# Will this change to a Trainium2 kernel pass its check?

The kernel runs 3 model parts in a row (pythia410, gru, glmedge) on the 8 cores of one Trainium2 chip. It is written with Tile and Bass and kept as a source tree under src/, which a build step joins into one file. The check builds it, runs it in the instruction-level simulator with the race detector on, and compares the outputs with a reference. The source before the change passes.

## The change

~~~diff
--- a/src/common/consts.py
+++ b/src/common/consts.py
@@ -1,6 +1,6 @@
 from src.common.names import ALU, BF16, F32, FAR, P
 def table():
-    return [("ident", (P, P), BF16), ("ones", (P, P), BF16), ("avg", (P, P), BF16), ("mask", (P, 2, P), BF16), ("power", (P, 1), F32)]
+    return [("ident", (P, P), BF16), ("ones", (P, P), BF16), ("avg", (P, P), BF16), ("mask", (P, 2, P), BF16), ("power", (P, 1), F32), ("ident32", (P, P), F32)]
 def make(L, k):
     pool = L.pool
     g = pool.eng
--- a/src/common/norms.py
+++ b/src/common/norms.py
@@ -1,6 +1,20 @@
-from src.common.names import ALU
-def rsqrt(dve, pool, out, v, eps, power):
-    read = dve.mark(dve.eng.tensor_scalar(out, v, eps, None, op0=ALU.add))
-    pool.wait(read)
-    return read, pool.mark(pool.eng.tensor_tensor(out, out, power.to_broadcast(list(out.shape)), op=ALU.pow))
+from src.common.names import ALU, P
+from src.common.pe import chain
+def power(L, k, col, v, eps):
+    dve, pool, n = L.dve, L.pool, v.shape[0]
+    a = dve.mark(dve.eng.tensor_scalar(col, v, eps, None, op0=ALU.add))
+    pool.wait(k.ready, a)
+    return pool.mark(pool.eng.tensor_tensor(col, col, k.power[0:n, :], op=ALU.pow))
+def inverse_root(L, k, ring, tiles, n, eps, col):
+    pe, blocks = L.pe, [(at, min(P, n - at)) for at in range(0, n, P)]
+    bank, done = ring.take(pe), []
+    for j, (at, rows) in enumerate(blocks):
+        v = bank.f32(2)[0:rows, j:j + 1]
+        L.dve.wait(pe.mark(chain(pe, v, [(t[:, at:at + rows], k.avg[:, 0:1]) for t in tiles])))
+        done.append(power(L, k, col[0:rows, j:j + 1], v, eps))
+    yield 0.3
+    pe.wait(*done, k.wide_in)
+    for j, (at, rows) in enumerate(blocks):
+        ins = pe.eng.matmul(bank.f32(n)[:, at:at + rows], col[0:rows, j:j + 1].to_broadcast([rows, P]), k.ident32[0:rows, 0:rows], start=True, stop=True)
+    return bank, pe.mark(ins)
 
--- a/src/glmedge/attend.py
+++ b/src/glmedge/attend.py
@@ -21,9 +21,9 @@
     yield 0.7
     m.s = bank = ring.take(pe)
     s = bank.t[0:BG, 0:257]
-    pe.wait(a, pr)
+    pe.wait(a, pr, k.wide_in)
     for j in range(2):
-        pe.eng.transpose(s[:, j * P:(j + 1) * P], m.sT[:, j, :], m.ident32[:])
+        pe.eng.transpose(s[:, j * P:(j + 1) * P], m.sT[:, j, :], k.ident32[:])
     m.s_in = pe.mark(pe.eng.matmul(s[:, 256:257], m.pr[:].rearrange("p b g -> p (b g)"), m.one[:], start=True, stop=True))
     yield 0.7
 def soft(L, m, k, ring):
--- a/src/glmedge/plan.py
+++ b/src/glmedge/plan.py
@@ -4,9 +4,9 @@
 BG = B * G
 def early():
     return [("wkv", (P, KT, 256), BF16), ("kT", (P, B, 2, P), BF16), ("vc", (P, B, 2, P), BF16), ("kc", (P, 2, 4, 2, P), BF16, (0, 3)), ("csb", (P, 2), BF16),
-            ("csf", (P, 2), F32), ("swap", (P, 64, 2), BF16), ("rt", (P, P), BF16), ("sel", (BG, B), BF16), ("one", (P, 1), F32), ("ident32", (P, P), F32),
+            ("csf", (P, 2), F32), ("swap", (P, 64, 2), BF16), ("rt", (P, P), BF16), ("sel", (BG, B), BF16), ("one", (P, 1), F32),
             ("yg", (P, CORES, 48), BF16), ("y", (P, CORES, B), BF16), ("sqy", (P, CORES, B), BF16), ("h", (P, KT, B), BF16),
-            ("rs", (P, B), F32), ("qkv", (P, 6, B), BF16), ("qT", (P, B, G), BF16), ("kn", (P, B), BF16), ("vn", (B, P), BF16),
+            ("rs", (P, 2), F32), ("root", (P, B), F32), ("qkv", (P, 6, B), BF16), ("qT", (P, B, G), BF16), ("kn", (P, B), BF16), ("vn", (B, P), BF16),
             ("pr", (P, B, G), F32), ("mx", (BG, 2), F32), ("den", (BG, 2), F32),
             ("pn", (BG, B), BF16), ("pT", (P, 2, BG), BF16), ("pnT", (B, BG), BF16),
             ("mixb", (P, G, B), BF16), ("y2T", (P, 2, 48), BF16)]
--- a/src/glmedge/prepare.py
+++ b/src/glmedge/prepare.py
@@ -17,7 +17,6 @@
     dve = L.dve
     e = dve.eng
     dve.wait(*m.cs_in, m.swap_in, k.ready)
-    e.tensor_copy(m.ident32[:], k.ident[:])
     a = dve.mark(e.tensor_copy(m.csf[:], m.csb[:]))
     dve.wait(a)
     a = dve.mark(e.tensor_scalar(m.rt[:], m.swap[:].rearrange("p i r -> p (i r)"), m.csf[:, 1:2], None, op0=ALU.mult))
--- a/src/glmedge/project.py
+++ b/src/glmedge/project.py
@@ -1,5 +1,5 @@
 from src.common.names import ALU, BF16, CORES, P, bass
-from src.common.norms import rsqrt
+from src.common.norms import inverse_root
 from src.common.pe import chain
 from src.glmedge.config import B, EPS, G, KT
 def rms(L, m, v, k, ring, pid, yg_in):
@@ -12,13 +12,12 @@
     for i in range(2):
         ins = dve.eng.tensor_tensor(m.h[:, 8 * i:8 * i + 8, :], m.y[:], v.f32("e_g_a", 8 * i, 8).unsqueeze(2).to_broadcast([P, 8, B]), op=ALU.mult)
     m.h_in = dve.mark(ins)
-    bank = ring.take(pe)
     pe.wait(a)
-    a = pe.mark(chain(pe, bank.f32(B), [(k.avg[:], m.sqy[:, i, :]) for i in range(CORES)]))
-    dve.wait(a)
-    read, m.rs_in = rsqrt(dve, L.pool, m.rs[:], bank.f32(B), EPS, k.power[:])
-    bank.free = (read,)
-    yield 0.3
+    root, r = yield from inverse_root(L, k, ring, [m.sqy[:, i, :] for i in range(CORES)], B, EPS, m.rs)
+    act.wait(r)
+    m.root_in = act.mark(act.eng.copy(m.root[:], root.f32(B)))
+    root.free = (m.root_in,)
+    yield 0.1
 def project(L, m, ring):
     pe, dve = L.pe, L.dve
     bank = ring.take(pe)
@@ -28,8 +27,8 @@
         pe.wait(m.h_in, *(m.wkv_in if c > 3 else m.wq_in))
         a = pe.mark(chain(pe, out[:, c, :], [(w[:, i, :], m.h[:, i, :]) for i in range(KT)]))
         yield 0.45
-    dve.wait(a, m.rs_in)
-    m.qkv_in = dve.mark(dve.eng.tensor_tensor(m.qkv[:], out, m.rs[:].unsqueeze(1).to_broadcast([P, 6, B]), op=ALU.mult))
+    dve.wait(a, m.root_in)
+    m.qkv_in = dve.mark(dve.eng.tensor_tensor(m.qkv[:], out, m.root[:].unsqueeze(1).to_broadcast([P, 6, B]), op=ALU.mult))
     bank.free = (m.qkv_in,)
     yield 0.0
 def rotate(L, m, k, ring):
--- a/src/gru/mlp.py
+++ b/src/gru/mlp.py
@@ -1,5 +1,5 @@
 from src.common.names import ACT, ALU, P
-from src.common.norms import rsqrt
+from src.common.norms import inverse_root
 from src.common.pe import chain, turn
 from src.gru.config import B, EPS, KT
 def project(L, m, v, ring, X, odd, s0, s1):
@@ -7,7 +7,7 @@
     bank = ring.take(pe)
     pe.wait(m.h_in[s1], *m.wo_in)
     done = pe.mark(chain(pe, bank.f32(s1 - s0, B), [(m.wo[:, i, :], m.hT[:, s0 + 1:s1 + 1, i, :]) for i in range(KT)]))
-    x, x1 = odd.rearrange("p c t -> p (c t)")[:, cols], m.rs[:, 0, 0:n]
+    x, x1 = odd.rearrange("p c t -> p (c t)")[:, cols], m.x1[:, 0:n]
     dve.wait(done, v.ready)
     a = dve.mark(dve.eng.scalar_tensor_tensor(m.x1h[:, cols], bank.f32(n), v.f32("g_b_o"), x, op0=ALU.add, op1=ALU.add))
     b = dve.mark(dve.eng.scalar_tensor_tensor(x1, bank.f32(n), v.f32("g_b_o"), x, op0=ALU.add, op1=ALU.add))
@@ -39,21 +39,20 @@
         ins = chain(pe, out[:, u, :], [(m.wup[:, i, u * P:(u + 1) * P], m.cc[:, i, 0:n]) for i in range(KT)])
     done = pe.mark(ins)
     yield 16 * (0.004 + n * 0.00047)
-    other = ring.take(pe)
     pe.wait(m.sq_in)
-    a = pe.mark(chain(pe, other.f32(n), [(k.avg[:], m.sq[:, i, 0:n]) for i in range(KT)]))
-    dve.wait(a)
-    read, r = rsqrt(dve, L.pool, m.rs[:, 1, 0:n], other.f32(n), EPS, k.power[:])
-    other.free = (read,)
+    root, r = yield from inverse_root(L, k, ring, [m.sq[:, i, :] for i in range(KT)], n, EPS, m.rs)
+    act.wait(r, m.x1_in[s0])
+    r = act.mark(act.eng.copy(m.x1[:, 0:n], root.f32(n)))
+    root.free = (r,)
     dve.wait(r, done)
-    a = dve.mark(dve.eng.tensor_tensor(out, out, m.rs[:, 1, 0:n].unsqueeze(1).to_broadcast([P, 2, n]), op=ALU.mult))
+    a = dve.mark(dve.eng.tensor_tensor(out, out, m.x1[:, 0:n].unsqueeze(1).to_broadcast([P, 2, n]), op=ALU.mult))
     act.wait(a, m.hid_sent)
     for u in range(2):
         ins = act.eng.activation(m.hid[:, u * n:u * n + n], out[:, u, :], ACT.Relu, bias=m.bup[:, u:u + 1])
     a = act.mark(ins)
     bank.free = (a,)
     m.hg_in, m.hid_sent = X.hid.gather(m.hg[:, :, 0:2 * n], m.hid[:, 0:2 * n], "R p x -> S p R x", a)
-    yield 8 * (0.004 + n * 0.00047)
+    yield n * 0.0022
 def narrow(L, m, k, ring, X, Q, y1d, s0, s1):
     pe, act, n = L.pe, L.act, (s1 - s0) * B
     blocks = [(at, min(P, n - at)) for at in range(0, n, P)]
--- a/src/gru/plan.py
+++ b/src/gru/plan.py
@@ -7,7 +7,7 @@
             ("wdn", (P, 2 * KT, P), BF16), ("bcol", (P, 3, B), BF16), ("h0", (B, 9, P), BF16), ("hT", (P, STEPS + 1, KT, B), BF16),
             ("th", (P, 2 * B), F32), ("mine", (P, 2, B), BF16), *gates, ("bup", (P, 2), F32),
             ("x1h", (P, STEPS * B), BF16), ("x1l", (P, STEPS * B), BF16), ("xa", (P, KT, MOST), BF16), ("cc", (P, KT, MOST), BF16),
-            ("sq", (P, KT, MOST), BF16), ("rs", (P, 2, MOST), F32), ("hid", (P, 2 * MOST), BF16), ("hg", (P, CORES, 2 * MOST), BF16),
+            ("sq", (P, KT, MOST), BF16), ("x1", (P, MOST), F32), ("rs", (P, 2), F32), ("hid", (P, 2 * MOST), BF16), ("hg", (P, CORES, 2 * MOST), BF16),
             ("brow", (1, P), BF16), ("yT", (P, 48), BF16), ("rows", (P, 2, P), BF16)]
 def place(arena, at):
     t, end = arena.table("g", table(), at)
--- a/src/pythia410/ln.py
+++ b/src/pythia410/ln.py
@@ -1,4 +1,5 @@
 from src.common.names import ALU, BF16, P
+from src.common.norms import power
 from src.common.pe import turn
 from src.pythia410.config import EPS, KT, D
 def norm(L, m, k, ring, X, j):
@@ -11,12 +12,7 @@
     dve.wait(a)
     a = dve.mark(e.bn_aggr(m.mv[0:n, j, :], m.st[0:n, j].rearrange("p a s -> p (a s)")))
     dve.wait(a)
-    a = dve.mark(e.tensor_scalar(m.rs[0:n, j:j + 1], m.mv[0:n, j, 1:2], EPS, None, op0=ALU.add))
-    dve.wait(a)
-    a = dve.mark(e.reciprocal(m.rs[0:n, j:j + 1], m.rs[0:n, j:j + 1]))
-    act.wait(a)
-    a = act.mark(act.eng.sqrt(m.rs[0:n, j:j + 1], m.rs[0:n, j:j + 1]))
-    dve.wait(a)
+    dve.wait(power(L, k, m.rs[0:n, j:j + 1], m.mv[0:n, j, 1:2], EPS))
     a = dve.mark(e.tensor_scalar(m.xh[0:n, j, :], x, m.mv[0:n, j, 0:1], m.rs[0:n, j:j + 1], op0=ALU.subtract, op1=ALU.mult))
     yield 0.0
     bank = ring.take(pe)
@@ -30,9 +26,7 @@
         m.xs_in[c] = act.mark(act.eng.copy(m.xs[:, c], tx[:, :, 32 * i:32 * i + 32]))
     bank.free = (m.xs_in[c],)
     yield 0.3
-def warm(L, m, k, ring):
-    L.act.wait(k.ready)
-    L.act.eng.sqrt(m.mx[:, 0, 0, 0:1], k.ones[:, 0:1])
+def warm(L, k, ring):
     bank = ring.take(L.pe)
     L.pe.wait(k.ready)
     for _ in range(12):
--- a/src/pythia410/plan.py
+++ b/src/pythia410/plan.py
@@ -2,13 +2,13 @@
 from src.common.names import BF16, CORES, F32, P
 from src.pythia410.config import CH, CHUNKS, D, KT, NT, T
 def front():
-    return [("land", (P, 3, CORES, KT, 32), BF16, (0, 3)), ("xT1", (P, KT, CH), BF16, (0, 3)), ("xT0", (P, KT, CH), BF16), ("wqkv", (P, 3, KT, P), BF16), ("wup", (P, KT, 512), BF16), ("xb", (P, 2, 2, CH), BF16), ("sq", (P, 2, 2, CH), BF16), ("tn", (P, 2, 2, CH), BF16)]
+    return [("land", (P, 3, CORES, KT, 32), BF16, (0, 3)), ("xT1", (P, KT, CH), BF16, (0, 3)), ("xT0", (P, KT, CH), BF16), ("wqkv", (P, 3, KT, P), BF16), ("wup", (P, KT, 512), BF16)]
 def back():
     return [("bqkv", (P, 6, 64), F32), ("brow", (1, 3, P), BF16), ("bup", (P, 4), F32), ("bout", (P, 1), F32),
             ("vecb", (P, 38), BF16), ("vec", (P, 38), F32), ("cs", (P, 2, 8, NT), BF16), ("st", (P, 2, 2, 6), F32), ("mv", (P, 2, 2), F32), ("rs", (P, 2), F32), 
             ("fr", (P, 2, 4, 16), F32), ("m4", (P, 2, 4, 4, 8), F32), ("qb", (P, 2, 4, 64), BF16),
             ("wdn", (P, 4, D), BF16), ("wo", (P, D), BF16), ("qk", (66, 4, T), BF16), ("va", (P, NT, 2, 65), BF16),
-            ("mx", (P, 2, 2, 4), F32), ("nm", (P, 2, 2), BF16), ("xs", (P, CHUNKS, KT, 32), BF16, (0, 4)), ("pT", (P, 4, NT, P), BF16, (1, 5)), ("rc", (P, 2, 2), F32),
+            ("mx", (P, 2, 2, 4), F32), ("idle", (P, 1), F32), ("nm", (P, 2, 2), BF16), ("xs", (P, CHUNKS, KT, 32), BF16, (0, 4)), ("pT", (P, 4, NT, P), BF16, (1, 5)), ("rc", (P, 2, 2), F32),
             ("mix", (P, 2, 2, 64), BF16), ("mixT", (P, 2, CH), BF16), ("hid", (P, 2, 4, CH), BF16),
             ("part", (P, CORES, CH), BF16, (1, 5)), ("recv", (P, CORES, CH), BF16),
             ("xc", (P, NT, P), BF16), ("y0T", (P, CH), BF16), ("odd", (P, 4, P), BF16), ("rowsT", (P, 2, P), BF16),
@@ -23,7 +23,7 @@
     m.xT = [m.xT0, m.xT1]
     m.xh_done, m.x_in, m.xs_in, m.land_in, m.xT_in, m.xT_done, m.vec_in = {}, {}, {}, {}, {}, {}, {}
     m.qb_free, m.qk_in, m.v_in, m.nm_in, m.nm_free, m.pT_in, m.pT_free = [None] * 2, {}, {}, {}, [None] * 2, {}, [None] * 4
-    m.mix_free, m.mixT_in, m.mixT_free, m.xb_free, m.hid_in, m.hid_free = [None] * 2, {}, [None] * 2, [None] * 2, {}, [None] * 2
+    m.mix_free, m.mixT_in, m.mixT_free, m.hid_in, m.hid_free = [None] * 2, {}, [None] * 2, {}, [None] * 2
     m.part_in, m.part_sent, m.mix_in, m.recv_in, m.y_read, m.rows_sent, m.xg_in = {}, None, {}, {}, None, (), {}
     return m, mid, end
 
--- a/src/pythia410/prepare.py
+++ b/src/pythia410/prepare.py
@@ -5,6 +5,7 @@
 def constants(L, m, k):
     m.ones_in = L.pool.mark(L.pool.eng.memset(m.va[:, :, :, 64:65], 1.0))
     L.act.wait(k.ready)
+    k.wide_in = L.act.mark(L.act.eng.copy(k.ident32[:], k.ident[:]))
     for h in range(2):
         ins = L.act.eng.copy(m.qk[64:66, 2 + h, :], k.ident[64:66, 64 + h:65 + h].to_broadcast([2, T]))
     m.pick_in = L.act.mark(ins)
@@ -46,7 +47,5 @@
     b = dve.mark(dve.eng.tensor_tensor(m.bup[:], out, m.vec[:, 32:36], op=ALU.add))
     dve.eng.tensor_tensor(m.bout[:], m.vec[:, 36:37], m.vec[:, 37:38], op=ALU.add)
     bank.free = (b,)
-    dve.wait(b)
-    dve.eng.tensor_scalar(m.bup[:], m.bup[:], 0.5, None, op0=ALU.mult)
     m.wup_ready = fold(dve, [m.wup[:, j, :] for j in range(KT)], m.vec[:, 16:16 + KT], a, ready)
 
--- a/src/pythia410/up.py
+++ b/src/pythia410/up.py
@@ -1,35 +1,18 @@
-from math import pi, sqrt
-from src.common.names import ACT, ALU
+from src.common.names import ACT
 from src.common.pe import chain
 from src.pythia410.config import CH, KT
-A = sqrt(2 / pi)
-def up(L, m, ring, c):
-    pe, act, dve = L.pe, L.act, L.dve
+def up(L, m, k, ring, c):
+    pe, act = L.pe, L.act
     for hh in range(2):
         bank = ring.take(pe)
-        s = bank.f32(2, CH)
         pe.wait(m.xT_in[c], m.wup_ready)
         for a in range(2):
-            h = 2 * hh + a
-            ins = chain(pe, s[:, a, :], [(m.wup[:, i, h:512:4], m.xT[c % 2][:, i, :]) for i in range(KT)])
-            if a == 0:
-                yield 1.0
-        done = pe.mark(ins)
-        m.xT_done[c] = done
-        y, q, t = m.xb[:, hh], m.sq[:, hh], m.tn[:, hh]
-        act.wait(done, m.xb_free[hh])
-        for f, o in ((ACT.Identity, y), (ACT.Square, q)):
-            for a in range(2):
-                ins = act.eng.activation(o[:, a, :], s[:, a, :], f, bias=m.bup[:, 2 * hh + a:2 * hh + a + 1], scale=0.5)
-        e = act.mark(ins)
-        bank.free = (e,)
-        dve.wait(e)
-        x = dve.mark(dve.eng.tensor_scalar(q, q, 8 * 0.044715 * A, 2 * A, op0=ALU.mult, op1=ALU.add))
-        dve.wait(x)
-        x = dve.mark(dve.eng.tensor_tensor(q, q, y, op=ALU.mult))
-        act.wait(x)
-        x = act.mark(act.eng.activation(t, q, ACT.Tanh))
-        dve.wait(x, m.hid_free[c % 2])
-        m.xb_free[hh] = m.hid_in[c] = dve.mark(dve.eng.scalar_tensor_tensor(m.hid[:, c % 2, 2 * hh:2 * hh + 2, :], t, 1.0, y, op0=ALU.add, op1=ALU.mult))
-        yield 1.0
+            h, s = 2 * hh + a, bank.f32(2, CH)[:, a, :]
+            m.xT_done[c] = pe.mark(chain(pe, s, [(m.wup[:, i, h:512:4], m.xT[c % 2][:, i, :]) for i in range(KT)]))
+            act.wait(m.xT_done[c], m.hid_free[c % 2])
+            m.hid_in[c] = act.mark(act.eng.activation(m.hid[:, c % 2, h, :], s, ACT.Gelu_apprx_tanh, bias=m.bup[:, h:h + 1]))
+            bank.free = (m.hid_in[c],)
+            if h == 3:
+                act.eng.activation(m.idle[:], k.ones[:, 0:1], ACT.Exp)
+            yield 1.0
 
--- a/src/schedule.py
+++ b/src/schedule.py
@@ -22,10 +22,10 @@
     loads.vectors(p, S, w.pi, 0)
     loads.biases(p, S, w.pi)
     loads.qkv_weights(p, Q, w.pi)
+    loads.angles(p, S, w.pi)
+    loads.vectors(p, S, w.pi, 1)
     loads.up_weights(p, S, w.pi)
-    loads.vectors(p, S, w.pi, 1)
-    loads.angles(p, S, w.pi)
-    warm(L, p, k, ring)
+    warm(L, k, ring)
     run(norm(L, p, k, ring, w.X, 0))
     send(p, w.X, 0)
 def prepares(w):
@@ -51,14 +51,16 @@
     yield from e_prepare.rotation(L, e, k)
 def fronts(w):
     L, p, k, ring = w.L, w.p, w.k, w.ring
-    yield from spread(L, p, 0)
     for c in range(5):
         yield from qkv(L, p, k, ring, c)
-        yield from up(L, p, ring, c)
-        if c < 4:
-            yield from spread(L, p, c + 1)
         for t in (2 * c, 2 * c + 1):
             yield from attend.peaks(L, p, k, ring, t)
+def spreads(w):
+    for c in range(5):
+        yield from spread(w.L, w.p, c)
+def ups(w):
+    for c in range(5):
+        yield from up(w.L, w.p, w.k, w.ring, c)
 def backs(w):
     L, p, k, ring = w.L, w.p, w.k, w.ring
     for c in range(5):
@@ -115,24 +117,27 @@
     e_loads.values(e, S, w.ei)
     yield 0.0
     for q in range(6):
+        if q == 4:
+            e_loads.q_weights(e, S, w.ei, p.xT_in[4], p.xT_done[3])
+            yield 0.0
         e_loads.keys(e, S, w.ei, q)
         if q:
             yield 0.0
-    e_loads.q_weights(e, S, w.ei, p.xT_in[4], p.xT_done[3])
-    yield 0.0
     e_loads.out_weights(e, S, w.ei, p.xT_done[4])
     yield 0.0
 ORDER = (
-    ("PNPPOFPTTFFLNLFF FFFF F FFFF",
-     "FLO BB F BBBB FF BBBB FFBFF F BBBBBBBBB",
-     "FFFF O F BB F L BBBB FF CT BBBB L FFBCFF BBBBBBBBB",
-     "GGGGG F FFFFFFFF FC BB FT GGR KL M BBBBBBBB FF KL BBBB R O FFBCRFFR GGGGG BBBBBBBBB R",
-     "F FFFFFFFF R GGR BB C BBBB KL BBBB KL BBBB GGGR GG BCR BBBBBBBBB R L"),
-    ("FF GG C FF C FFRRFFL GGGGG FFFFFF R FFFFFF R BB EKR GG EEK BBBBBB EEEEE BBBBBB R",),
-    ("R BBBB E B EE BBBB R E BBBBB R E R EE C EEE C R",),
+    ("PNPPOXPTTFFLNLXUUFFUU FFFF",
+     "FLO BB F BBBB UU FF BBBBB UUX BBBBBBBBB",
+     "FFFF O F BB F L BBBB UU FF CT BBBBB UUC L BBBBBBBBB",
+     "GGGGG X FFFFFFFF FC BB FT GGR KL M BBBBBBBB FF KL UU BBBB R O BCUU RR GGGGGR BBBBBBBBB R",
+     "X FFFFFFFF L R GGR BB C BBBB KL BBBB KL BBBB GGGR GG BCR BBBBBBBBB R",
+     "FF R GG C FF UUUU"),
+    ("CL RR GGGGG FFFFFF R FFFFFF R BB EKR EGG RK EEEE BBBBBB EEE BBBBBB RR",
+     "BBBB E B EE BBBB"),
+    ("R E BBBBB RR E R EE C EEE C R",),
 )
 def parts(w):
-    chains = dict(P=prepares(w), N=norm(w.L, w.p, w.k, w.ring, w.X, 1), F=fronts(w), B=backs(w), C=close(w), T=late_sends(w), O=others(w), G=gru_steps(w), R=gru_rows(w),
+    chains = dict(P=prepares(w), N=norm(w.L, w.p, w.k, w.ring, w.X, 1), F=fronts(w), U=ups(w), X=spreads(w), B=backs(w), C=close(w), T=late_sends(w), O=others(w), G=gru_steps(w), R=gru_rows(w),
                   M=g_prepare.mlp(w.L, w.g, w.v, w.ring), K=glm_keys(w), E=glm(w), L=later_loads(w))
     rows = [*w.y0d[0:3], w.y1d[0]], [w.y0d[3], *w.y1d[1:3]], [w.y0d[4], w.y1d[3], w.y2d]
     begin(w)
~~~

## Review

The diff replaces rsqrt by inverse_root, which takes a bank with ring.take, reads it on the vector engine and later overwrites it by PE before one bank.free is set. Where are take and free defined, and which releases of banks exist over the whole of src/?

~~~text
$ grep -rnE 'def take|\.free\b|class .*:|ring = |Ring\(' src
src/main.py:42:        w.ring, w.g.banks = Ring(banks[0:6]), banks[6:8]
src/gru/mlp.py:14:    bank.free = (b,)
src/gru/mlp.py:31:    bank.free = (m.c_in[-1],)
src/gru/mlp.py:47:    other.free = (read,)
src/gru/mlp.py:54:    bank.free = (a,)
src/gru/mlp.py:72:    bank.free = (m.y1_in,)
src/gru/mlp.py:85:    bank.free = (a,)
src/gru/prepare.py:20:    bank.free = (m.h_in[0],)
src/gru/prepare.py:31:    bank.free = (dve.mark(dve.eng.tensor_tensor(m.bup[:], out, v.f32("g_b_mup", 0, 2), op=ALU.add)),)
src/schedule.py:19:    L, S, Q, k, p, ring = w.L, w.S, w.Q, w.k, w.p, w.ring
src/schedule.py:32:    L, k, p, ring = w.L, w.k, w.p, w.ring
src/schedule.py:53:    L, p, k, ring = w.L, w.p, w.k, w.ring
src/schedule.py:63:    L, p, k, ring = w.L, w.p, w.k, w.ring
src/schedule.py:83:    L, g, k, ring = w.L, w.g, w.k, w.ring
src/schedule.py:95:    L, e, k, ring = w.L, w.e, w.k, w.ring
src/common/arena.py:4:class Arena:
src/common/banks.py:2:class Bank:
src/common/banks.py:4:        self.t, self.free = tensor, ()
src/common/banks.py:19:class Ring:
src/common/banks.py:22:    def take(self, pe):
src/common/banks.py:26:            if bank.free is not None:
src/common/banks.py:27:                pe.wait(*bank.free)
src/common/banks.py:28:                bank.free = None
src/common/stream.py:1:class Stream:
src/common/lanes.py:1:class Lane:
src/common/lanes.py:17:class Lanes:
src/common/vectors.py:6:class Vectors:
src/common/vectors.py:22:        bank.free = (self.ready,)
src/common/exchange.py:1:class Channel:
src/common/point.py:5:class ToFirst:
src/pythia410/down.py:18:        bank.free = (m.part_in[c],)
src/pythia410/total.py:21:    bank.free = (y,)
src/pythia410/total.py:31:    bank.free = (r,)
src/pythia410/ln.py:31:    bank.free = (m.xs_in[c],)
src/pythia410/ln.py:40:    bank.free = (L.pe.mark(ins),)
src/pythia410/up.py:25:        bank.free = (e,)
src/pythia410/prepare.py:22:    bank.free = (m.cs_in,)
src/pythia410/prepare.py:34:    bank.free = (m.bqkv_in,)
src/pythia410/prepare.py:48:    bank.free = (b,)
src/pythia410/attend.py:23:            bank.free = (b,)
(58 lines in all)
~~~

The grep places take in src/common/banks.py at line 22; its pattern matches no call of ring.take, so the takers are not listed, and 18 of the 58 lines are not shown. The new up sets bank.free inside its loop over a and then yields. Which bank does take pick, and does a bank with free set count as available?

~~~text
$ cat -n src/common/banks.py | sed -n '1,32p'
1	from src.common.names import F32, P
2	class Bank:
3	    def __init__(self, tensor):
4	        self.t, self.free = tensor, ()
5	    def f32(self, *shape):
6	        return self._view(self.t[:, :], shape)
7	    def bf16(self, dtype, *shape):
8	        return self._view(self.t[:, :].bitcast(dtype), shape)
9	    @staticmethod
10	    def _view(ap, shape):
11	        n = 1
12	        for k in shape:
13	            n *= k
14	        ap = ap[:, 0:n]
15	        if len(shape) == 1:
16	            return ap
17	        names = " ".join(f"d{i}" for i in range(len(shape)))
18	        return ap.rearrange(f"p ({names}) -> p {names}", **{f"d{i}": k for i, k in enumerate(shape)})
19	class Ring:
20	    def __init__(self, banks):
21	        self.banks, self.k = banks, 0
22	    def take(self, pe):
23	        for _ in self.banks:
24	            bank = self.banks[self.k % len(self.banks)]
25	            self.k += 1
26	            if bank.free is not None:
27	                pe.wait(*bank.free)
28	                bank.free = None
29	                return bank
30	        raise RuntimeError("every bank is held")
31	def all_banks(nc, stack):
32	    return [Bank(stack.enter_context(nc.psum_tensor(f"bank{k}", [P, 512], F32))) for k in range(8)]
~~~

src/common/banks.py lines 22 to 29 show that a bank with free set counts as available, and that take goes round the ring's banks in turn (src/main.py line 42 gives six), skipping held ones. The new up thus releases its bank between its halves. How does src/schedule.py, edited in the diff's ORDER, interleave the chains?

~~~text
$ cat -n src/schedule.py | sed -n '30,109p'
30	    send(p, w.X, 0)
31	def prepares(w):
32	    L, k, p, ring = w.L, w.k, w.p, w.ring
33	    prepare.constants(L, p, k)
34	    yield 0.0
35	    prepare.qkv(L, p, k, ring)
36	    yield 0.0
37	    prepare.angles(L, p, k, ring)
38	    yield 0.0
39	    prepare.up(L, p, ring)
40	    yield 0.0
41	def others(w):
42	    L, k, v, g, e = w.L, w.k, w.v, w.g, w.e
43	    g_loads.vectors(v, w.S, w.gi, w.pid)
44	    e_loads.vectors(v, w.S, w.ei)
45	    yield 0.0
46	    e_prepare.tables(L, e)
47	    e_loads.angles(e, w.S, w.ei)
48	    yield 0.0
49	    v.turn(L, w.ring.take(L.pe), k.ident, k.ready)
50	    yield from g_prepare.state(L, g, v, k, w.ring)
51	    yield from e_prepare.rotation(L, e, k)
52	def fronts(w):
53	    L, p, k, ring = w.L, w.p, w.k, w.ring
54	    yield from spread(L, p, 0)
55	    for c in range(5):
56	        yield from qkv(L, p, k, ring, c)
57	        yield from up(L, p, ring, c)
58	        if c < 4:
59	            yield from spread(L, p, c + 1)
60	        for t in (2 * c, 2 * c + 1):
61	            yield from attend.peaks(L, p, k, ring, t)
62	def backs(w):
63	    L, p, k, ring = w.L, w.p, w.k, w.ring
64	    for c in range(5):
65	        for f in (attend.shift, attend.weights, attend.mix):
66	            for t in (2 * c, 2 * c + 1):
67	                yield from f(L, p, k, ring, t)
68	        yield from attend.turn_mix(L, p, k, ring, c)
69	        yield from down(L, p, ring, w.X, c)
70	def late_sends(w):
71	    for c in range(1, 5):
72	        send(w.p, w.X, c, w.p.recv_in[c - 3] if c > 2 else w.p.land_in[0])
73	        yield 0.0
74	def close(w):
75	    for c in range(5):
76	        yield from total(w.L, w.p, w.k, w.ring, w.X, w.Q, c, w.y0d)
77	def gru_steps(w):
78	    for c in range(4):
79	        yield from steps.drive(w.L, w.g, w.k, w.p.xg, w.p.xg_in, c)
80	        for s in (2 * c, 2 * c + 1):
81	            yield from steps.step(w.L, w.g, w.X, s)
82	def gru_rows(w):
83	    L, g, k, ring = w.L, w.g, w.k, w.ring
84	    for n, (s0, s1) in enumerate(GROUPS):
85	        yield from g_mlp.project(L, g, w.v, ring, w.X, w.p.odd, s0, s1)
86	        yield from g_mlp.center(L, g, k, ring, s0, s1)
87	        yield from g_mlp.widen(L, g, k, ring, w.X, s0, s1)
88	        yield from g_mlp.narrow(L, g, k, ring, w.X, w.Q, w.y1d[n], s0, s1)
89	        if n == 0:
90	            yield from g_mlp.first(L, g, k, ring, w.X, w.e.yg[:])
91	def glm_keys(w):
92	    for q in range(6):
93	        yield from e_prepare.keys(w.L, w.e, w.k, w.ring, q)
94	def glm(w):
95	    L, e, k, ring = w.L, w.e, w.k, w.ring
96	    yield from e_project.rms(L, e, w.v, k, ring, w.pid, w.g.yg_in)
97	    yield from e_project.project(L, e, ring)
98	    yield from e_project.rotate(L, e, k, ring)
99	    yield from e_attend.scores(L, e, k, ring)
100	    yield from e_attend.soft(L, e, k, ring)
101	    yield from e_attend.mix(L, e, ring, w.X)
102	    yield from output(L, e, k, ring, w.X, w.Q, w.pid, w.y2d)
103	def later_loads(w):
104	    S, p, g, e = w.S, w.p, w.g, w.e
105	    S.longest, S.ahead = 512, 3
106	    S.lane.wait(p.land_in[0])
107	    loads.down_weights(p, S, w.pi)
108	    yield 0.0
109	    g_loads.recurrent(g, S, w.gi, w.pid)
~~~

The read of src/common/banks.py showed a released bank is available at once; the order of chain steps then decides. Which rule turns the letters of ORDER into calls, and what do the steps of parts and the later loads do (src/schedule.py from line 109 on)?

~~~text
$ cat -n src/schedule.py | sed -n '109,165p'
109	    g_loads.recurrent(g, S, w.gi, w.pid)
110	    yield 0.0
111	    loads.columns(p, S, w.pi, w.pid)
112	    g_loads.mlp(g, S, w.gi)
113	    yield 0.0
114	    e_loads.kv_weights(e, S, w.ei)
115	    e_loads.values(e, S, w.ei)
116	    yield 0.0
117	    for q in range(6):
118	        e_loads.keys(e, S, w.ei, q)
119	        if q:
120	            yield 0.0
121	    e_loads.q_weights(e, S, w.ei, p.xT_in[4], p.xT_done[3])
122	    yield 0.0
123	    e_loads.out_weights(e, S, w.ei, p.xT_done[4])
124	    yield 0.0
125	ORDER = (
126	    ("PNPPOFPTTFFLNLFF FFFF F FFFF",
127	     "FLO BB F BBBB FF BBBB FFBFF F BBBBBBBBB",
128	     "FFFF O F BB F L BBBB FF CT BBBB L FFBCFF BBBBBBBBB",
129	     "GGGGG F FFFFFFFF FC BB FT GGR KL M BBBBBBBB FF KL BBBB R O FFBCRFFR GGGGG BBBBBBBBB R",
130	     "F FFFFFFFF R GGR BB C BBBB KL BBBB KL BBBB GGGR GG BCR BBBBBBBBB R L"),
131	    ("FF GG C FF C FFRRFFL GGGGG FFFFFF R FFFFFF R BB EKR GG EEK BBBBBB EEEEE BBBBBB R",),
132	    ("R BBBB E B EE BBBB R E BBBBB R E R EE C EEE C R",),
133	)
134	def parts(w):
135	    chains = dict(P=prepares(w), N=norm(w.L, w.p, w.k, w.ring, w.X, 1), F=fronts(w), B=backs(w), C=close(w), T=late_sends(w), O=others(w), G=gru_steps(w), R=gru_rows(w),
136	                  M=g_prepare.mlp(w.L, w.g, w.v, w.ring), K=glm_keys(w), E=glm(w), L=later_loads(w))
137	    rows = [*w.y0d[0:3], w.y1d[0]], [w.y0d[3], *w.y1d[1:3]], [w.y0d[4], w.y1d[3], w.y2d]
138	    begin(w)
139	    for lines, done in zip(ORDER, rows, strict=True):
140	        play(chains, *lines)
141	        yield done
~~~

The lines of src/schedule.py show ORDER fed to play at line 140, but not how play uses spaces and lines. Which file defines play, which functions take a bank, and which code reads or waits on x1, hid_in, xT_done and wide_in?

~~~text
$ grep -rnE 'def play|ring\.take|x1_in|hid_in\[|xT_done|hid_free|wide_in|hid_sent|\.x1\b' src
src/gru/mlp.py:7:    bank = ring.take(pe)
src/gru/mlp.py:16:    m.x1_in[s0] = dve.mark(dve.eng.tensor_tensor(m.x1l[:, cols], x1, m.x1h[:, cols], op=ALU.subtract))
src/gru/mlp.py:17:    m.xa_in, _ = X.x1.gather(m.xa[:, :, 0:n], m.x1h[:, cols], "R p t -> S p R t", a)
src/gru/mlp.py:21:    bank = ring.take(pe)
src/gru/mlp.py:35:    bank = ring.take(pe)
src/gru/mlp.py:42:    other = ring.take(pe)
src/gru/mlp.py:50:    act.wait(a, m.hid_sent)
src/gru/mlp.py:55:    m.hg_in, m.hid_sent = X.hid.gather(m.hg[:, :, 0:2 * n], m.hid[:, 0:2 * n], "R p x -> S p R x", a)
src/gru/mlp.py:60:    bank = ring.take(pe)
src/gru/mlp.py:62:    pe.wait(m.x1_in[s0], m.brow_in, k.ready, *m.wdn_in)
src/gru/mlp.py:80:    bank = ring.take(pe)
src/gru/plan.py:16:    m.hid_sent, m.rows_sent, m.x1_in = None, (), {}
src/gru/prepare.py:11:    bank = ring.take(pe)
src/gru/prepare.py:24:    bank = ring.take(pe)
src/schedule.py:49:    v.turn(L, w.ring.take(L.pe), k.ident, k.ready)
src/schedule.py:121:    e_loads.q_weights(e, S, w.ei, p.xT_in[4], p.xT_done[3])
src/schedule.py:123:    e_loads.out_weights(e, S, w.ei, p.xT_done[4])
src/common/weave.py:5:def play(chains, *lines):
src/pythia410/down.py:7:        bank = ring.take(pe)
src/pythia410/down.py:9:        pe.wait(m.mixT_in[c], m.hid_in[c], *m.wdn_in)
src/pythia410/down.py:20:    m.mixT_free[r] = m.hid_free[r] = b
src/pythia410/total.py:6:    bank = ring.take(pe)
src/pythia410/total.py:23:    bank = ring.take(pe)
src/pythia410/plan.py:24:    m.xh_done, m.x_in, m.xs_in, m.land_in, m.xT_in, m.xT_done, m.vec_in = {}, {}, {}, {}, {}, {}, {}
src/pythia410/plan.py:26:    m.mix_free, m.mixT_in, m.mixT_free, m.xb_free, m.hid_in, m.hid_free = [None] * 2, {}, [None] * 2, [None] * 2, {}, [None] * 2
src/pythia410/ln.py:22:    bank = ring.take(pe)
src/pythia410/ln.py:36:    bank = ring.take(L.pe)
src/pythia410/ln.py:45:    dve.wait(m.land_in[c], m.xT_done.get(c - 2))
src/pythia410/up.py:9:        bank = ring.take(pe)
src/pythia410/up.py:18:        m.xT_done[c] = done
src/pythia410/up.py:32:        dve.wait(x, m.hid_free[c % 2])
src/pythia410/up.py:33:        m.xb_free[hh] = m.hid_in[c] = dve.mark(dve.eng.scalar_tensor_tensor(m.hid[:, c % 2, 2 * hh:2 * hh + 2, :], t, 1.0, y, op0=ALU.add, op1=ALU.mult))
src/pythia410/prepare.py:13:    bank = ring.take(pe)
src/pythia410/prepare.py:27:    bank = ring.take(pe)
src/pythia410/prepare.py:39:    bank = ring.take(pe)
src/pythia410/attend.py:11:            bank = ring.take(pe)
src/pythia410/attend.py:31:    bank = ring.take(pe)
src/pythia410/attend.py:45:            bank = ring.take(pe)
src/pythia410/attend.py:59:    bank = ring.take(pe)
src/pythia410/attend.py:78:    bank = ring.take(pe)
(52 lines in all)
~~~

The grep places play in src/common/weave.py line 5; src/pythia410/ln.py line 45 reads xT_done by get, so a spread built too early would lose its wait, and down.py line 9 needs hid_in of the chunk. How does play use words, spaces and lines to order the steps U, X and B?

~~~text
$ cat -n src/common/weave.py | sed -n '1,50p'
1	def run(*stages):
2	    for s in stages:
3	        for _ in s:
4	            pass
5	def play(chains, *lines):
6	    for letter in "".join(lines).replace(" ", ""):
7	        if next(chains[letter], None) is None:
8	            raise ValueError(f"no piece of {letter} is left")
~~~

The order of steps now needs the takes in each one: which banks does attend take, one per step or held over several, and where does each free come (src/pythia410/attend.py, listed by the grep for takes)?

~~~text
$ cat -n src/pythia410/attend.py | sed -n '1,80p'
1	from src.common.names import ACT, ALU, AX, BF16, P
2	from src.common.pe import turn
3	from src.pythia410.config import SCALE
4	def peaks(L, m, k, ring, t):
5	    pe, dve, j, ts = L.pe, L.dve, t % 2, slice(t * P, (t + 1) * P)
6	    nk = (t + 1) * P
7	    n_c = -(-nk // 512)
8	    for h in range(2):
9	        for c in range(n_c):
10	            n = min(512, nk - c * 512)
11	            bank = ring.take(pe)
12	            s = bank.f32(n)
13	            pe.wait(m.qk_in[t])
14	            ins = pe.eng.matmul(s, m.qk[0:64, h, ts], m.qk[0:64, 2 + h, c * 512:c * 512 + n], start=True, stop=(c < n_c - 1))
15	            if c == n_c - 1:
16	                ins = pe.eng.matmul(s[:, n - P:n], k.ident[:], k.mask[:, 0, :], start=False, stop=True)
17	            a = pe.mark(ins)
18	            dve.wait(a, m.nm_free[j])
19	            if n_c == 1:
20	                b = dve.mark(dve.eng.tensor_reduce(m.nm[:, j, h:h + 1], s, axis=AX.X, op=ALU.max, negate=True))
21	            else:
22	                b = dve.mark(dve.eng.tensor_reduce(m.mx[:, j, h, c:c + 1], s, axis=AX.X, op=ALU.max))
23	            bank.free = (b,)
24	            if n_c > 1 and c == n_c - 1:
25	                dve.wait(b)
26	                b = dve.mark(dve.eng.tensor_reduce(m.nm[:, j, h:h + 1], m.mx[:, j, h, 0:n_c], axis=AX.X, op=ALU.max, negate=True))
27	            m.nm_in[t] = b
28	            yield 0.03 + n * 0.0005
29	def shift(L, m, k, ring, t):
30	    pe, act, j, ts = L.pe, L.act, t % 2, slice(t * P, (t + 1) * P)
31	    bank = ring.take(pe)
32	    pe.wait(m.nm_in[t])
33	    out = bank.bf16(BF16, P)[64:66, :]
34	    m.nm_free[j] = a = pe.mark(turn(pe, out, m.nm[:, j, :], k.ident))
35	    act.wait(a)
36	    m.nm_in[t] = act.mark(act.eng.copy(m.qk[64:66, 0:2, ts], out.unsqueeze(1).to_broadcast([2, 2, P])))
37	    bank.free = (m.nm_in[t],)
38	    yield 0.07
39	def weights(L, m, k, ring, t):
40	    pe, act, ts = L.pe, L.act, slice(t * P, (t + 1) * P)
41	    for h in range(2):
42	        slot = 2 * (t % 2) + h
43	        for j0 in range(0, t + 1, 4):
44	            jn = min(4, t + 1 - j0)
45	            bank = ring.take(pe)
46	            s = bank.f32(jn, P)
47	            pe.wait(m.nm_in[t], m.pick_in)
48	            for j in range(j0, j0 + jn):
49	                ins = pe.eng.matmul(s[:, j - j0, :], m.qk[0:66, 2 + h, j * P:(j + 1) * P], m.qk[0:66, h, ts], start=True, stop=(j != t))
50	                if j == t:
51	                    ins = pe.eng.matmul(s[:, j - j0, :], k.ident[:], k.mask[:, 1, :], start=False, stop=True)
52	            a = pe.mark(ins)
53	            act.wait(a, m.pT_free[slot], m.xh_done[0], m.xh_done[1])
54	            m.pT_in[slot] = act.mark(act.eng.activation(m.pT[:, slot, j0:j0 + jn, :], s, ACT.Exp, scale=SCALE))
55	            bank.free = (m.pT_in[slot],)
56	            yield 0.06 * jn
57	def mix(L, m, k, ring, t):
58	    pe, dve, r = L.pe, L.dve, t % 2
59	    bank = ring.take(pe)
60	    o = bank.f32(2, 65)
61	    for h in range(2):
62	        slot = 2 * r + h
63	        pe.wait(m.pT_in[slot], m.v_in[t], m.ones_in)
64	        for j in range(t + 1):
65	            ins = pe.eng.matmul(o[:, h, :], m.pT[:, slot, j, :], m.va[:, j, h, :], start=(j == 0), stop=(j == t))
66	        m.pT_free[slot] = a = pe.mark(ins)
67	        if h == 0:
68	            yield 0.055 * (t + 1)
69	    dve.wait(a)
70	    b = dve.mark(dve.eng.reciprocal(m.rc[:, r, :], o[:, :, 64]))
71	    dve.wait(b, m.mix_free[r])
72	    b = dve.mark(dve.eng.tensor_tensor(m.mix[:, r], o[:, :, 0:64], m.rc[:, r, :].unsqueeze(2).to_broadcast([P, 2, 64]), op=ALU.mult))
73	    bank.free = (b,)
74	    m.mix_in[t] = b
75	    yield 0.055 * (t + 1)
76	def turn_mix(L, m, k, ring, c):
77	    pe, dve = L.pe, L.dve
78	    bank = ring.take(pe)
79	    out = bank.bf16(BF16, 2, P)
80	    for j in range(2):
~~~

src/common/weave.py line 6 plays letters strictly in sequence, spaces ignored; with src/pythia410/attend.py, each UU pair stays adjacent, so no take falls between halves. The plan hunks shrink front and move ident32, though. Where do the arena and each place function put tiles?

~~~text
$ grep -rnE '[Aa]rena|\bmid\b|\bend\b|size|self\.(top|at|spans|live|lim)|def (place|table|early|late|front|back)|reuse|for name' src
src/main.py:5:from src.common.arena import SIZE, Arena
src/main.py:33:    with nc.sbuf_tensor("arena", [P, SIZE // 2], BF16), ExitStack() as stack:
src/main.py:34:        A = Arena(nc, base)
src/main.py:40:        print("arena end", at, "of", SIZE)
src/gru/plan.py:4:def table():
src/gru/plan.py:12:def place(arena, at):
src/gru/plan.py:13:    t, end = arena.table("g", table(), at)
src/gru/plan.py:17:    return m, end
src/gru/loads.py:3:    for name in ("g_m", "b_m", "b_mup", "b_o"):
src/schedule.py:52:def fronts(w):
src/schedule.py:62:def backs(w):
src/schedule.py:70:def late_sends(w):
src/schedule.py:103:def later_loads(w):
src/common/arena.py:4:class Arena:
src/common/arena.py:7:    def place(self, name, shape, dtype, at, life):
src/common/arena.py:8:        size = prod(shape[1:]) * BYTES[dtype]
src/common/arena.py:9:        if at % 32 or at + size > SIZE:
src/common/arena.py:10:            raise ValueError(f"{name}: bytes {at} to {at + size} of {SIZE}")
src/common/arena.py:12:            if at < hi and lo < at + size and first <= life[1] and life[0] <= last:
src/common/arena.py:14:        self.regions.append((name, at, at + size, life))
src/common/arena.py:18:    def table(self, prefix, rows, at, life=(0, 9)):
src/common/arena.py:20:        for name, shape, dtype, *own in rows:
src/common/consts.py:2:def table():
src/common/vectors.py:4:def table():
src/common/vectors.py:8:        self.t, self.at, self.n, self.marks = t, {}, 0, []
src/common/vectors.py:12:        self.at[name] = self.n
src/common/vectors.py:24:        return self.t.col[:, self.at[name] + k:self.at[name] + k + n]
src/common/vectors.py:26:        return self.t.colb[:, self.at[name] + k:self.at[name] + k + n]
src/pythia410/plan.py:4:def front():
src/pythia410/plan.py:6:def back():
src/pythia410/plan.py:16:def place(arena, at):
src/pythia410/plan.py:17:    f, mid = arena.table("p", front(), at, (0, 4))
src/pythia410/plan.py:18:    b, end = arena.table("p", back(), mid, (0, 5))
src/pythia410/plan.py:19:    b["csr"] = arena.place("p_csr", (NT, 2, 1024), BF16, at=arena.at("p_part"), life=(0, 0))
src/pythia410/plan.py:21:        b[name] = arena.place("p_" + name, (P, 2, D), BF16, at=arena.at("p_pT") + 4096 * n, life=(0, 0))
src/pythia410/plan.py:28:    return m, mid, end
src/pythia410/loads.py:5:    m.vec_in[part] = [stream.load(m.vecb[:, at:at + n], i[name].rearrange("(p k) -> p k", p=P)) for name, at, n in cols]
src/build.py:3:The modules import each other as usual, by full path: "from src.common.arena import place", "from src.common import arena".
src/build.py:148:            end = old if isinstance(old, int) else col + len(old.encode())
src/build.py:149:            lines[line - 1] = lines[line - 1][:col] + new.encode() + lines[line - 1][end:]
(53 lines in all)
~~~

The other open hazard is in the GRU rows, where m.x1 now holds both x1 and the root. Does src/gru/mlp.py read rs or x1 elsewhere, and which banks are held across the new yield?

~~~text
$ cat -n src/gru/mlp.py | sed -n '1,76p'
1	from src.common.names import ACT, ALU, P
2	from src.common.norms import rsqrt
3	from src.common.pe import chain, turn
4	from src.gru.config import B, EPS, KT
5	def project(L, m, v, ring, X, odd, s0, s1):
6	    pe, dve, n, cols = L.pe, L.dve, (s1 - s0) * B, slice(s0 * B, s1 * B)
7	    bank = ring.take(pe)
8	    pe.wait(m.h_in[s1], *m.wo_in)
9	    done = pe.mark(chain(pe, bank.f32(s1 - s0, B), [(m.wo[:, i, :], m.hT[:, s0 + 1:s1 + 1, i, :]) for i in range(KT)]))
10	    x, x1 = odd.rearrange("p c t -> p (c t)")[:, cols], m.rs[:, 0, 0:n]
11	    dve.wait(done, v.ready)
12	    a = dve.mark(dve.eng.scalar_tensor_tensor(m.x1h[:, cols], bank.f32(n), v.f32("g_b_o"), x, op0=ALU.add, op1=ALU.add))
13	    b = dve.mark(dve.eng.scalar_tensor_tensor(x1, bank.f32(n), v.f32("g_b_o"), x, op0=ALU.add, op1=ALU.add))
14	    bank.free = (b,)
15	    dve.wait(b)
16	    m.x1_in[s0] = dve.mark(dve.eng.tensor_tensor(m.x1l[:, cols], x1, m.x1h[:, cols], op=ALU.subtract))
17	    m.xa_in, _ = X.x1.gather(m.xa[:, :, 0:n], m.x1h[:, cols], "R p t -> S p R t", a)
18	    yield 8 * (0.004 + n * 0.00047)
19	def center(L, m, k, ring, s0, s1):
20	    pe, act, dve, n = L.pe, L.act, L.dve, (s1 - s0) * B
21	    bank = ring.take(pe)
22	    pe.wait(m.xa_in, k.ready)
23	    a = pe.mark(chain(pe, bank.f32(n), [(k.avg[:], m.xa[:, i, 0:n]) for i in range(KT)]))
24	    dve.wait(a)
25	    m.c_in = []
26	    for half in (slice(0, KT // 2), slice(KT // 2, KT)):
27	        c = m.cc[:, half, 0:n]
28	        m.c_in.append(dve.mark(dve.eng.tensor_tensor(c, m.xa[:, half, 0:n], bank.f32(n).unsqueeze(1).to_broadcast([P, KT // 2, n]), op=ALU.subtract)))
29	        act.wait(m.c_in[-1])
30	        m.sq_in = act.mark(act.eng.square(m.sq[:, half, 0:n], c))
31	    bank.free = (m.c_in[-1],)
32	    yield 8 * (0.004 + n * 0.00047)
33	def widen(L, m, k, ring, X, s0, s1):
34	    pe, act, dve, n = L.pe, L.act, L.dve, (s1 - s0) * B
35	    bank = ring.take(pe)
36	    pe.wait(*m.c_in, m.wup_ready)
37	    out = bank.f32(2, n)
38	    for u in range(2):
39	        ins = chain(pe, out[:, u, :], [(m.wup[:, i, u * P:(u + 1) * P], m.cc[:, i, 0:n]) for i in range(KT)])
40	    done = pe.mark(ins)
41	    yield 16 * (0.004 + n * 0.00047)
42	    other = ring.take(pe)
43	    pe.wait(m.sq_in)
44	    a = pe.mark(chain(pe, other.f32(n), [(k.avg[:], m.sq[:, i, 0:n]) for i in range(KT)]))
45	    dve.wait(a)
46	    read, r = rsqrt(dve, L.pool, m.rs[:, 1, 0:n], other.f32(n), EPS, k.power[:])
47	    other.free = (read,)
48	    dve.wait(r, done)
49	    a = dve.mark(dve.eng.tensor_tensor(out, out, m.rs[:, 1, 0:n].unsqueeze(1).to_broadcast([P, 2, n]), op=ALU.mult))
50	    act.wait(a, m.hid_sent)
51	    for u in range(2):
52	        ins = act.eng.activation(m.hid[:, u * n:u * n + n], out[:, u, :], ACT.Relu, bias=m.bup[:, u:u + 1])
53	    a = act.mark(ins)
54	    bank.free = (a,)
55	    m.hg_in, m.hid_sent = X.hid.gather(m.hg[:, :, 0:2 * n], m.hid[:, 0:2 * n], "R p x -> S p R x", a)
56	    yield 8 * (0.004 + n * 0.00047)
57	def narrow(L, m, k, ring, X, Q, y1d, s0, s1):
58	    pe, act, n = L.pe, L.act, (s1 - s0) * B
59	    blocks = [(at, min(P, n - at)) for at in range(0, n, P)]
60	    bank = ring.take(pe)
61	    out = [bank.f32(2, P)[0:rows, j, :] for j, (_, rows) in enumerate(blocks)]
62	    pe.wait(m.x1_in[s0], m.brow_in, k.ready, *m.wdn_in)
63	    for j, (at, rows) in enumerate(blocks):
64	        t = slice(s0 * B + at, s0 * B + at + rows)
65	        chain(pe, out[j], [(k.ones[0:1, 0:rows], m.brow[:]), (m.x1h[:, t], k.ident[:]), (m.x1l[:, t], k.ident[:])], first=(j == 0), last=False)
66	    pe.wait(m.hg_in)
67	    for j, (at, rows) in reversed(list(enumerate(blocks))):
68	        a = pe.mark(chain(pe, out[j], [(m.hg[:, i // 2, i % 2 * n + at:i % 2 * n + at + rows], m.wdn[:, i, :]) for i in range(2 * KT)], first=False, last=(j == 0)))
69	    act.wait(a, *m.rows_sent)
70	    for j, (_, rows) in enumerate(blocks):
71	        m.y1_in = act.mark(act.eng.copy(m.rows[0:rows, j, :], out[j]))
72	    bank.free = (m.y1_in,)
73	    m.rows_sent = []
74	    for j, (at, rows) in enumerate(blocks):
75	        dst, src = y1d[at:at + rows, :].rearrange("p (r c) -> p r c", c=P), m.rows[0:rows, j, :]
76	        m.rows_sent += [Q.store(dst[:, 0, :], src, m.y1_in), X.first.send(("y1", "y1b")[j], lambda rank, dst=dst: dst[:, rank, :], src, m.y1_in)]
~~~

src/gru/mlp.py lines 13 and 16 read and write x1 before x1_in[s0], which the new act.wait covers. The lines of widen read their bank after both halves, whereas the new up lets ACT read one half while PE writes the other, and inverse_root lets DVE do so when n exceeds P. What do the documents say of same-bank access?

~~~text
$ grep -rnE '[Bb]ank.*(read|writ|collision|same|race|conflict|fatal|engine)|(same|one|whole|PSUM) bank|zero.region|start=True|program order.*(race|order)|Gelu_apprx_tanh' docs
(library or docs, not printed)
~~~

The library may enforce such a rule in the race detector. Where do lib/concourse sources speak of PSUM bank conflicts between engines, of pending zero regions, or of the Gelu_apprx_tanh function used in the diff?

~~~text
$ grep -rnE '[Bb]ank.*(collision|conflict|race|same|fatal|overlap)|same (PSUM )?bank|zero.region|pending.zero|[Gg]elu_apprx_tanh' lib/concourse
(library or docs, not printed)
~~~

docs/trainium-docs/memories/02-psum.md line 11 describes a collision when PE writes and ACT or DVE reads one bank and quadrant at once, and programming-models/02-tile.md line 303 names the pair of a PE write and a DVE read; lib confirmed that Gelu_apprx_tanh exists. Does the documentation say that the simulator's race detector reports this for disjoint columns, and whether explicit waits are required outside Tile's own ordering?

~~~text
$ grep -rnE '([Rr]ace detect|[Ss]imulator|CoreSim|interp).*(PSUM|bank|collision)|(PSUM|bank|COLLISION).*([Rr]ace detect|[Ss]imulator|CoreSim|interp)|PSUM_COLLISION|tile_critical.*(order|bank)' docs
(library or docs, not printed)
~~~

The documentation answered yes: docs/trainium-docs/memories/02-psum.md line 206 says that the simulator's race detector reports unordered accesses by two engines to one bank and quadrant, whatever their bytes. The up hunk has such a pair. Whether Tile itself adds ordering around the explicit marks was not read in src/main.py and stays open. What does the check report for the changed kernel?

## Verdict

1. The change evacuates each half of an up bank by its own Gelu on ACT. The old up marked PE after both chains, and ACT waited on that mark before reading.
2. In the new up, ACT waits on the chain of a=0 and reads that half. PE then starts the chain of a=1 in the same bank, and its pe.wait stands before the loop, so nothing orders that write with the ACT read. src/common/banks.py lines 26-28 wait on free only in take, and line 32 makes each tensor one bank. The bytes differ, but the race detector works by bank and quadrant (02-psum.md line 206).
3. inverse_root likely repeats this when n exceeds P: DVE reads column 0 while PE writes column 1. The value of n was not read.
4. Early release: src/common/weave.py lines 6-8 play letters in sequence and each U pair in ORDER is adjacent, so no take falls between the halves. Closed.
5. x1: src/gru/mlp.py line 16 reads it before x1_in[s0], which the new act.wait covers. Closed in widen.
6. Lost waits: ln.py line 45 takes xT_done.get(c - 2); each X from the third on follows the U steps of chunk c - 2. The remaining waits, the arena offsets, the load order and Tile's own ordering stay open.
7. Step 2 weighs most: ACT and PE meet unordered in one PSUM bank, reported as a data race.

Forecast: data race.

## The check

~~~text
tile_stack_pythia410_gru_glmedge.py: 40 modules, 1314 lines
E   concourse.bass_interp.WorkerRaceCondition: Worker process crashed during simulation: 1 (exit code 1), 2 (exit code 1), 3 (exit code 1), 4 (exit code 1), 5 (exit code 1), 6 (exit code 1), 8 (exit code 1)
E   Worker 1 raised bass_rust.PsumBankConflict: PSUM bank conflict (core 0): Activation READ(bank2) and the earlier PE WRITE(bank2) both use PSUM bank 2, partitions 0-31, and nothing orders them: the earlier instruction is PE instruction #117 and engine Activation is only synchronized with PE instructions through #109. Two engines may not access one 2048-byte PSUM bank within the same 32-partition quadrant at the same time, reads included and whether or not their bytes overlap (here partitions 0-127 on PE and 0-127 on Activation): the bank is one single-ported RAM per partition and the hardware does not arbitrate. On trn2 the NEFF runs to completion and NRT reports TRAINIUM_NC_ERROR_TYPE_PSUM_COLLISION (NRT_EXEC_COMPLETED_WITH_ERR, code 1004), a colliding read can return corrupted data and a colliding Activation or DVE write is mostly dropped; measured for every pairing of a PE write, an Activation read or write and a DVE read or write in one block, clean across quadrants and across banks. Order the two with a semaphore wait, or put them on different banks. (neuron-cc's scheduler fen
E   Prior Instruction I-562 :  PE Matmult out=[dt.float32@bank2_set+256:[[512, 128], [1, 256]]] in=[dt.bfloat16@timed_kernel/p_xT0_112_set+1792:[[2048, 128], [1, 256]], dt.bfloat16@timed_kernel/p_wup_114_set+3585:[[4096, 128], [4, 128]]] start_tensor_calc=False stop_tensor_calc=True tile_size=(128, 128) tile_position=(0, 0)  update:S[lane_pe]++1 layer=timed_kernel
E   Current Instruction I-554 : ACT Activation wait:S[lane_pe]>=9 out=[dt.bfloat16@timed_kernel/p_hid_140_set:[[2048, 128], [1, 256]]] in=[dt.float32@bank2_set:[[512, 128], [1, 256]], dt.float32@timed_kernel/p_bup_117_set:[[4, 128], [1, 1]], 1, 0] func=ActivationFunctionType.Gelu_apprx_tanh  update:S[lane_act]++1 layer=timed_kernel
E   Prior WRITE AP: PhysicalAccessPattern(ap=[[512, 128], [1, 256]], offset=256, dtype=dt.float32, dynamic_ap_info=None, memref='bank2', memsetref='bank2_set', shape_register=None, bass_ap=None)
E   Current READ AP: PhysicalAccessPattern(ap=[[512, 128], [1, 256]], offset=0, dtype=dt.float32, dynamic_ap_info=None, memref='bank2', memsetref='bank2_set', shape_register=None, bass_ap=None)
E   Prior Instruction Traceback:
E     File "test_sim_stack_pythia410_gru_glmedge.py", line 1161, in test_tile_stack_pythia410_gru_glmedge
E       _rtest()
E     File "test_sim_stack_pythia410_gru_glmedge.py", line 867, in test_tile_stack_pythia410_gru_glmedge
E       _ret = tile_stack_pythia410_gru_glmedge_kernel(tc, ins, outs)
E     File "src/main.py:44, in tile_stack_pythia410_gru_glmedge_kernel
E       store(tc, w, schedule__parts(w), tensors)
E     File "src/main.py:63, in store
E       rows = next(parts)
E     File "src/schedule.py:145, in schedule__parts
E       common_weave__play(chains, *lines)
E     File "src/common/weave.py:7, in common_weave__play
E       if next(chains[letter], None) is None:
E     File "src/schedule.py:63, in schedule__ups
E       yield from pythia410_up__up(w.L, w.p, w.k, w.ring, c)
E     File "src/pythia410/up.py:11, in pythia410_up__up
E       m.xT_done[c] = pe.mark(common_pe__chain(pe, s, [(m.wup[:, i, h:512:4], m.xT[c % 2][:, i, :]) for i in range(pythia410_config__KT)]))
E     File "src/common/pe.py:3, in common_pe__chain
E       ins = pe.eng.matmul(out, w, x, start=(first and i == 0), stop=(last and i == len(pairs) - 1))
E   Current Instruction Traceback:
E     File "test_sim_stack_pythia410_gru_glmedge.py", line 1161, in test_tile_stack_pythia410_gru_glmedge
E       _rtest()
E     File "test_sim_stack_pythia410_gru_glmedge.py", line 867, in test_tile_stack_pythia410_gru_glmedge
E       _ret = tile_stack_pythia410_gru_glmedge_kernel(tc, ins, outs)
E     File "src/main.py:44, in tile_stack_pythia410_gru_glmedge_kernel
E       store(tc, w, schedule__parts(w), tensors)
E     File "src/main.py:63, in store
E       rows = next(parts)
E     File "src/schedule.py:145, in schedule__parts
E       common_weave__play(chains, *lines)
E     File "src/common/weave.py:7, in common_weave__play
E       if next(chains[letter], None) is None:
E     File "src/schedule.py:63, in schedule__ups
E       yield from pythia410_up__up(w.L, w.p, w.k, w.ring, c)
E     File "src/pythia410/up.py:13, in pythia410_up__up
E       m.hid_in[c] = act.mark(act.eng.activation(m.hid[:, c % 2, h, :], s, common_names__ACT.Gelu_apprx_tanh, bias=m.bup[:, h:h + 1]))
E   (The other workers' errors are in this exception's `raised`, and on stderr.)
1 failed
~~~

## Finding the cause

The check names an ACT read of bank2 in the Gelu at src/pythia410/up.py line 13 against the PE write of the other half at line 11. The same pattern stands in inverse_root when n exceeds P. Which values do GROUPS, MOST, STEPS, B and CH have?

~~~text
$ grep -rnE '\b(GROUPS|MOST|STEPS|CH|B|P|EPS)\b.* = ' src
src/gru/config.py:2:STEPS, B, KT = 8, 64, 8
src/gru/config.py:3:GROUPS = ((0, 1), (1, 3), (3, 5), (5, 8))
src/gru/config.py:4:MOST = 192
src/gru/config.py:5:EPS = 1e-5
src/common/names.py:5:P, CORES = 128, 8
src/pythia410/config.py:4:CH = 256
src/pythia410/config.py:6:EPS, SCALE = 1e-5, 0.125
src/glmedge/config.py:2:B, G, KT = 24, 4, 16
src/glmedge/config.py:3:EPS, SCALE = 1e-6, 0.088388348
~~~

The diff shows src/common/norms.py in its changed form; how do its chain, power and the two-block loop stand now, line by line?

~~~text
$ cat -n src/common/norms.py | sed -n '1,20p'
1	from src.common.names import ALU, P
2	from src.common.pe import chain
3	def power(L, k, col, v, eps):
4	    dve, pool, n = L.dve, L.pool, v.shape[0]
5	    a = dve.mark(dve.eng.tensor_scalar(col, v, eps, None, op0=ALU.add))
6	    pool.wait(k.ready, a)
7	    return pool.mark(pool.eng.tensor_tensor(col, col, k.power[0:n, :], op=ALU.pow))
8	def inverse_root(L, k, ring, tiles, n, eps, col):
9	    pe, blocks = L.pe, [(at, min(P, n - at)) for at in range(0, n, P)]
10	    bank, done = ring.take(pe), []
11	    for j, (at, rows) in enumerate(blocks):
12	        v = bank.f32(2)[0:rows, j:j + 1]
13	        L.dve.wait(pe.mark(chain(pe, v, [(t[:, at:at + rows], k.avg[:, 0:1]) for t in tiles])))
14	        done.append(power(L, k, col[0:rows, j:j + 1], v, eps))
15	    yield 0.3
16	    pe.wait(*done, k.wide_in)
17	    for j, (at, rows) in enumerate(blocks):
18	        ins = pe.eng.matmul(bank.f32(n)[:, at:at + rows], col[0:rows, j:j + 1].to_broadcast([rows, P]), k.ident32[0:rows, 0:rows], start=True, stop=True)
19	    return bank, pe.mark(ins)
~~~

The message points to src/pythia410/up.py lines 11 and 13. What exactly are the lines from the take to the free, so that a take per half can be put in their place?

~~~text
$ cat -n src/pythia410/up.py | sed -n '1,18p'
1	from src.common.names import ACT
2	from src.common.pe import chain
3	from src.pythia410.config import CH, KT
4	def up(L, m, k, ring, c):
5	    pe, act = L.pe, L.act
6	    for hh in range(2):
7	        bank = ring.take(pe)
8	        pe.wait(m.xT_in[c], m.wup_ready)
9	        for a in range(2):
10	            h, s = 2 * hh + a, bank.f32(2, CH)[:, a, :]
11	            m.xT_done[c] = pe.mark(chain(pe, s, [(m.wup[:, i, h:512:4], m.xT[c % 2][:, i, :]) for i in range(KT)]))
12	            act.wait(m.xT_done[c], m.hid_free[c % 2])
13	            m.hid_in[c] = act.mark(act.eng.activation(m.hid[:, c % 2, h, :], s, ACT.Gelu_apprx_tanh, bias=m.bup[:, h:h + 1]))
14	            bank.free = (m.hid_in[c],)
15	            if h == 3:
16	                act.eng.activation(m.idle[:], k.ones[:, 0:1], ACT.Exp)
17	            yield 1.0
~~~

The check gave messages from several workers, printed in part. Does check.log name other bank conflicts, in other banks, engines or files, than that of the Gelu?

~~~text
$ grep -rnE 'raised |PsumBankConflict|bank conflict|RaceCondition' check.log
464:E   concourse.bass_interp.WorkerRaceCondition: Worker process crashed during simulation: 1 (exit code 1), 2 (exit code 1), 3 (exit code 1), 4 (exit code 1), 5 (exit code 1), 6 (exit code 1), 8 (exit code 1)
465:E   Worker 1 raised bass_rust.PsumBankConflict: PSUM bank conflict (core 0): Activation READ(bank2) and the earlier PE WRITE(bank2) both use PSUM bank 2, partitions 0-31, and nothing orders them: the earlier instruction is PE instruction #117 and engine Activation is only synchronized with PE instructions through #
~~~

The printed lines of check.log show the ACT and PE conflict in bank2 for worker 1 (core 0); the errors of the other workers are not printed. src/gru/config.py lines 2 and 3 make the last group n = (8 - 5) * 64 = 192, above P = 128 (src/common/names.py line 5), so inverse_root runs two blocks there and has the same fault. Does ordering both places let the check pass?

PsumBankConflict names the Gelu at src/pythia410/up.py line 13 reading columns 0 to 255 of bank2 while the PE matmul of line 11 writes columns 256 to 511; ACT is synchronized with PE through #109, the write is #117. The change moved the ACT read into the loop over a, so line 12 waits for one half, and PE starts the other half in the same bank with no wait on ACT. By the message the rule goes by bank and 32-partition quadrant, not by bytes. src/common/norms.py lines 11 to 14 do the same: for n = 192 DVE reads column 0 while PE writes column 1 in the same bank, partitions 0 to 63. The cure is a bank for each up half, and both chains ahead of the DVE reads.

~~~diff
--- a/src/common/norms.py
+++ b/src/common/norms.py
@@ -9,9 +9,10 @@
     pe, blocks = L.pe, [(at, min(P, n - at)) for at in range(0, n, P)]
     bank, done = ring.take(pe), []
     for j, (at, rows) in enumerate(blocks):
-        v = bank.f32(2)[0:rows, j:j + 1]
-        L.dve.wait(pe.mark(chain(pe, v, [(t[:, at:at + rows], k.avg[:, 0:1]) for t in tiles])))
-        done.append(power(L, k, col[0:rows, j:j + 1], v, eps))
+        ins = chain(pe, bank.f32(2)[0:rows, j:j + 1], [(t[:, at:at + rows], k.avg[:, 0:1]) for t in tiles])
+    L.dve.wait(pe.mark(ins))
+    for j, (_, rows) in enumerate(blocks):
+        done.append(power(L, k, col[0:rows, j:j + 1], bank.f32(2)[0:rows, j:j + 1], eps))
     yield 0.3
     pe.wait(*done, k.wide_in)
     for j, (at, rows) in enumerate(blocks):
--- a/src/pythia410/up.py
+++ b/src/pythia410/up.py
@@ -4,10 +4,10 @@
 def up(L, m, k, ring, c):
     pe, act = L.pe, L.act
     for hh in range(2):
-        bank = ring.take(pe)
         pe.wait(m.xT_in[c], m.wup_ready)
         for a in range(2):
-            h, s = 2 * hh + a, bank.f32(2, CH)[:, a, :]
+            bank = ring.take(pe)
+            h, s = 2 * hh + a, bank.f32(CH)
             m.xT_done[c] = pe.mark(chain(pe, s, [(m.wup[:, i, h:512:4], m.xT[c % 2][:, i, :]) for i in range(KT)]))
             act.wait(m.xT_done[c], m.hid_free[c % 2])
             m.hid_in[c] = act.mark(act.eng.activation(m.hid[:, c % 2, h, :], s, ACT.Gelu_apprx_tanh, bias=m.bup[:, h:h + 1]))
~~~

The bank conflicts in up and in the 192-column group are likely gone and the kernel likely passes. The largest open risk is a place that was not read, such as the arena offsets after the plan changes or the moved loads.

~~~text
tile_stack_pythia410_gru_glmedge.py: 40 modules, 1315 lines
Relative error of output 0 in the simulator: 3.566e-03
Relative error of output 1 in the simulator: 4.819e-03
Relative error of output 2 in the simulator: 5.914e-03
1 passed
~~~

The fix was run again with one part left out at a time (lines of the changed kernel):
- src/common/norms.py:12: needed; without it: E   concourse.bass_interp.WorkerRaceCondition: Worker process crashed during simulation: 1 (exit code 1), 2 (exit code 1), 3 (exit code 1), 4 (exit code 1), 5 (exit code 1), 6 (exit code 1), 7 (exit c
- src/pythia410/up.py:7: needed; without it: E   RuntimeError: every bank is held
- src/pythia410/up.py:10: needed; without it: E   NameError: name 'bank' is not defined

## Why

In the changed src/pythia410/up.py, ACT waits for one half's chain and runs the Gelu on that half, while PE goes on to write the other half of the same bank with no wait on ACT. The first run names this pair as PsumBankConflict on bank2: disjoint columns, shared partitions. In src/common/norms.py, inverse_root had a like pattern between DVE and PE for n = 192. Without the edit at its line 12 the run ended in WorkerRaceCondition, but the printed text breaks off before naming a pair. Leaving out parts of the up edit gave other errors, so those runs do not isolate it.

In these runs, an ACT read unordered with PE's write to other columns of the same bank and partitions failed, while reads after both chains, or from separate banks, held.

Read before the verdict: src/common/banks.py:1-32, src/schedule.py:30-109, src/schedule.py:109-165, src/common/weave.py:1-50, src/pythia410/attend.py:1-80, src/gru/mlp.py:1-76.
